# Will this change to a Trainium2 kernel pass its check?

The kernel runs 3 model parts in a row (bertl, olmo1, exaone) on the 8 cores of one Trainium2 chip. It is written with Tile and Bass and kept as a source tree under src/, which a build step joins into one file. The check builds it, runs it in the instruction-level simulator with the race detector on, and compares the outputs with a reference. The source before the change passes.

## The change

~~~diff
--- a/src/bertl/attention.py
+++ b/src/bertl/attention.py
@@ -60,16 +60,16 @@
             k.dve.tensor_scalar(p, p, stat[:, 2, u : u + 1], None, ALU.mult).then_inc(k.sem("b_scaled"))
 def act(k):
     stat = k.t["stat"]
-    for i in range(UNITS + 4):
+    for i in range(UNITS + 2):
         if i < UNITS:
             b, r = work(plan.W_ATT + i)
             k.act.wait_ge(k.sem("b_max"), i + 1)
             if i >= 4:
                 k.act.wait_ge(*filled(k, turn, plan.T_ATT + i - 4))
             k.act.activation(k.t["p"][:, i % 4, :], k.bank[b][:, :384], ACT.Exp, bias=stat[:, 0, i : i + 1], accum_out=stat[:, 1, i : i + 1]).then_inc(k.free[b])
-        if i >= 4:
-            copy_turned(k, i - 4)
-        if i in (11, UNITS + 3):
+        if i >= 2:
+            copy_turned(k, i - 2)
+        if i in (10, UNITS + 1):
             copy_mix(k, i // 12)
 def copy_turned(k, u):
     b, r = turn(plan.T_ATT + u)
--- a/src/bertl/ffn.py
+++ b/src/bertl/ffn.py
@@ -1,7 +1,7 @@
 from src.bertl import plan
 from src.bertl.config import BD, BU, OWN, PEER, TOK
 from src.common import norms
-from src.common.banks import emptied, filled, hold, keep_warm, work
+from src.common.banks import emptied, hold, keep_warm, turn, work
 from src.common.exchange import PAIR, to_peer
 from src.common.kit import ACT, ALU
 from src.common.stream import fetched, rows_view, slot
@@ -34,9 +34,9 @@
     k.pool.wait_ge(k.sem("b_h1"), 8)
     to_peer(k, k.t["h1_peer"][:].rearrange("p m c -> p (m c)"), k.t["h1"][:].rearrange("p m c -> p (m c)"), "r_b_h1")
 def down(k, who):
-    uses = [plan.L_DOWN + 2 * (who == OWN) + z for z in range(2)]
-    for u in uses:
-        b, r = hold(u)
+    ring, u = ((hold, plan.L_DOWN), (turn, plan.T_DOWN))[who]
+    for z in range(2):
+        b, r = ring(u + z)
         k.pe.wait_ge(k.free[b], r)
     for q in range(4):
         w = rows_view(slot(k, plan.N_DOWN + q), 4, 1024)
@@ -45,31 +45,31 @@
             k.pe.wait_ge(*emptied(k, work, plan.W_UP + 8 * who + 2 * q + a))
         for i in range(4):
             for m in range(8):
-                b, r = hold(uses[m // 4])
+                b, r = ring(u + m // 4)
                 mm = k.pe.matmul(k.bank[b][:, m % 4 * TOK : m % 4 * TOK + TOK], w[:, i, m * 128 : m * 128 + 128], k.t["hid"][:, who, 4 * q + i, :],
                                  start=q + i + m % 4 == 0, stop=q == 3 and i == 3 and m % 4 == 3, skip_group_check=True)
                 if q == 3 and i == 3 and m % 4 == 3:
                     mm.then_inc(k.ready[b])
         if q < 3 and who == OWN:
             mm.then_inc(k.sem("b_down_read"))
-    (send_part if who == PEER else residual)(k, uses)
-def send_part(k, uses):
-    for z, u in enumerate(uses):
-        b, r = hold(u)
+    (send_part if who == PEER else residual)(k)
+def send_part(k):
+    for z in range(2):
+        b, r = turn(plan.T_DOWN + z)
         engine = (k.act, k.dve)[z]
-        engine.wait_ge(*filled(k, hold, u))
+        engine.wait_ge(k.ready[b], r + 1)
         dst, src = k.t["y_part"][:, 4 * z : 4 * z + 4, :], k.bank[b][:, : 4 * TOK].rearrange("p (m c) -> p m c", m=4)
         copy = k.act.copy(dst, src) if z == 0 else k.dve.tensor_copy(dst, src)
         copy.then_inc(k.free[b])
-        k.pool.wait_ge(*emptied(k, hold, u))
+        k.pool.wait_ge(k.free[b], r + 1)
     to_peer(k, k.t["y_peer"][:].rearrange("p m c -> p (m c)"), k.t["y_part"][:].rearrange("p m c -> p (m c)"), "r_b_y")
     k.dve.wait_ge(k.sem("b_x1n"), 8)
     k.dve.wait_ge(k.sem("r_b_y"), PAIR)
     k.dve.tensor_tensor(k.t["x1n"][:], k.t["x1n"][:], k.t["y_peer"][:], ALU.add).then_inc(k.sem("b_x1n"))
-def residual(k, uses):
+def residual(k):
     k.dve.wait_ge(k.sem("b_x1n"), 9)
     for m in range(8):
-        b, r = hold(uses[m // 4])
+        b, r = hold(plan.L_DOWN + m // 4)
         if m % 4 == 0:
             k.dve.wait_ge(k.ready[b], r + 1)
         op = k.dve.scalar_tensor_tensor(k.t["y"][:, m, :], k.bank[b][:, m % 4 * TOK : m % 4 * TOK + TOK], k.t["b_vec"][:, BD + m : BD + m + 1],
@@ -77,6 +77,6 @@
         op.then_inc(k.free[b] if m % 4 == 3 else k.sem("b_y"))
         if m % 4 == 3:
             k.dve.wait_ge(k.sem("b_y"), m - m // 4)
-            k.dve.wait_ge(*emptied(k, hold, uses[m // 4]))
+            k.dve.wait_ge(k.free[b], r + 1)
             norms.add_tiles(k, k.t["y"][:, m - 3 : m + 1, :], k.t["fsum"][:, m // 4, :])
 
--- a/src/bertl/loads.py
+++ b/src/bertl/loads.py
@@ -16,7 +16,7 @@
     for q in range(4):
         out.append(block(k, plan.N_UP + q, w["w_up"][:, q * 512 : q * 512 + 512], 8, 512, filled(k, work, plan.W_UP + 8 + 2 * q + 1)))
     for q in range(4):
-        read = (k.sem("b_down_read"), q + 1) if q < 3 else filled(k, hold, plan.L_DOWN + 3)
+        read = (k.sem("b_down_read"), q + 1) if q < 3 else filled(k, hold, plan.L_DOWN + 1)
         out.append(block(k, plan.N_DOWN + q, w["w_down"][q * 512 : q * 512 + 512, :], 4, 1024, read))
     return out
 def fetch_block_rows(k, pid):
--- a/src/bertl/plan.py
+++ b/src/bertl/plan.py
@@ -9,12 +9,13 @@
 T_OWN = T_VEC + 1
 T_ATT = T_OWN + 1
 T_NEXT = T_ATT + 12
-T_ROWS = T_NEXT + 3
+T_DOWN = T_NEXT + 3
+T_ROWS = T_DOWN + 2
 T_END = T_ROWS + 1
 L_MIX = 0
 L_NORM_A = L_MIX + 2
 L_DOWN = L_NORM_A + 2
-L_NORM_M = L_DOWN + 4
+L_NORM_M = L_DOWN + 2
 L_END = L_NORM_M + 2
 N_QK, N_V, N_O, N_UP, N_DOWN = 0, 1, 2, 4, 8
 N_END = N_DOWN + 4
--- a/src/olmo1/oproj.py
+++ b/src/olmo1/oproj.py
@@ -15,12 +15,12 @@
     for j in range(2):
         mm = k.pe.matmul(k.bank[b], k.t["mix2"][:, j, t * 128 : t * 128 + 128], w[:, j, n * 512 : n * 512 + 512], start=j == 0, stop=j == 1)
     mm.then_inc(k.ready[b])
-    engine = (k.act, k.dve)[n % 2]
+    engine = (k.act, k.dve, k.act, k.act)[n]
     engine.wait_ge(k.ready[b], r + 1)
     if t >= 2 and n < 2:
         engine.wait_ge(k.sem(f"o_mid_sent{t - 2}"), 16)
     dst = k.t[f"part_o{t % 2}"][:, n * 512 : n * 512 + 512]
-    copy = k.act.copy(dst, k.bank[b]) if n % 2 == 0 else k.dve.tensor_copy(dst, k.bank[b])
+    copy = k.act.copy(dst, k.bank[b]) if n != 1 else k.dve.tensor_copy(dst, k.bank[b])
     copy.then_inc(k.free[b])
     if n == 3:
         send(k, t)
--- a/src/order.py
+++ b/src/order.py
@@ -14,10 +14,10 @@
 MIDDLE += [("sum", 2), ("keys", 4), ("sum", 3), ("mean", 1), ("keys", 5), ("scale", 1)] + [("keys", j) for j in range(4)]
 G = [[(z, 1, i) for z in ("gate", "up")] for i in range(8)]
 D = [[("down", t, n) for n in range(4)] for t in range(4)]
-LAST = [(z, 0, i) for i in range(8) for z in ("gate", "up")] + D[0] + D[1] + [("red", 0), ("hand_over",)] + G[0] + [("rows", 0)]
-LAST += [("project",), G[1][0], ("head_norm",), G[1][1], ("rotate",), G[2][0], ("score",), G[2][1], ("red", 1), G[3][0], ("weights",), G[3][1], ("mix3",)]
-LAST += [*G[4], ("rows", 1), ("mixed",), ("o3",), *G[5], *G[6], ("x31",), G[7][0], ("x31_norm",), G[7][1], *D[2][:2], ("gu3",), *D[2][2:], D[3][0], ("d3",)]
-LAST += [*D[3][1:3], ("red", 2), D[3][3], ("fin",), ("rows", 2), ("fin_norm",), ("red", 3), ("rows", 3), ("fin_rows",)]
+LAST = [(z, 0, i) for i in range(8) for z in ("gate", "up")] + D[0] + D[1] + [("red", 0), ("hand_over",), *G[0], ("rows", 0), *G[1]]
+LAST += [("project",), G[2][0], ("head_norm",), G[2][1], ("rotate",), G[3][0], ("score",), G[3][1], ("red", 1), G[4][0], ("weights",), G[4][1], ("mix3",)]
+LAST += [*G[5], ("rows", 1), ("mixed",), ("o3",), *G[6], *G[7], D[2][0], ("x31",), D[2][1], ("x31_norm",), D[2][2], ("gu3",), D[2][3], ("d3",), *D[3][:3]]
+LAST += [("red", 2), D[3][3], ("rows", 2), ("fin",), ("fin_norm",), ("red", 3), ("rows", 3), ("fin_rows",)]
 ORDER = MIDDLE + LAST
 USES = {"scores": (1, 0, 0), "weigh": (0, 0, 0), "turned": (0, 1, 0), "mix": (0, 0, 1), "op": (1, 0, 0), "sum": (1, 0, 0), "mean": (0, 0, 1), "scale": (0, 0, 1)}
 USES |= {"keys": (0, 1, 0), "gate": (1, 0, 0), "up": (0, 0, 0), "down": (1, 0, 0), "red": (1, 0, 0), "rows": (0, 2, 0), "hand_over": (0, 0, 0)}
~~~

## Review

The diff shortens the lag in act of src/bertl/attention.py from four units to two, while the wait on filled(turn, T_ATT + i - 4) for i >= 4 stays. Which instructions on the tensor engine and the vector engine stand between the exponentials and copy_turned, and in what order do they wait?

~~~text
$ cat -n src/bertl/attention.py | sed -n '1,80p'
1	from src.bertl import plan
2	from src.bertl.config import BV
3	from src.common.banks import emptied, filled, hold, turn, work
4	from src.common.kit import ACT, ALU, X
5	UNITS = 12
6	def where(u):
7	    return u // 6, u % 6 // 2, u % 2
8	def run(k):
9	    pe(k)
10	    dve(k)
11	    act(k)
12	def pe(k):
13	    for u in range(4):
14	        k.pe.wait_ge(*emptied(k, work, plan.W_QKV + u))
15	    for pair in range(UNITS // 2 + 2):
16	        if pair < UNITS // 2:
17	            for u in (2 * pair, 2 * pair + 1):
18	                scores(k, u)
19	        if 1 <= pair <= UNITS // 2:
20	            for u in (2 * pair - 2, 2 * pair - 1):
21	                transposes(k, u)
22	        if pair in (4, 7):
23	            mix(k, pair // 5)
24	def scores(k, u):
25	    b, r = work(plan.W_ATT + u)
26	    j, t, half = where(u)
27	    h = slice(half * 64, half * 64 + 64)
28	    k.pe.wait_ge(k.free[b], r)
29	    k.pe.matmul(k.bank[b][:, :384], k.t["q"][h, j, t * 128 : t * 128 + 128], k.t["k"][h, j, :], start=True, stop=True).then_inc(k.ready[b])
30	def transposes(k, u):
31	    b, r = turn(plan.T_ATT + u)
32	    k.pe.wait_ge(k.sem("b_scaled"), u + 1)
33	    k.pe.wait_ge(k.free[b], r)
34	    for a in range(3):
35	        mm = k.pe.matmul(k.bank[b][:, a * 128 : a * 128 + 128], k.t["p"][:, u % 4, a * 128 : a * 128 + 128], k.tab["ident"], start=True, stop=True)
36	    mm.then_inc(k.ready[b])
37	def mix(k, j):
38	    for u in (6 * j + 4, 6 * j + 5):
39	        k.pe.wait_ge(*emptied(k, turn, plan.T_ATT + u))
40	    b, r = hold(plan.L_MIX + j)
41	    k.pe.wait_ge(k.free[b], r)
42	    for a in range(3):
43	        for half in range(2):
44	            h, c = slice(half * 64, half * 64 + 64), (2 * j + half) * 64
45	            mm = k.pe.matmul(k.bank[b][h, :384], k.t["v"][:, a, c : c + 64], k.t[f"pt{j}"][:, half, a, :], start=a == 0, stop=a == 2)
46	    mm.then_inc(k.ready[b])
47	def dve(k):
48	    stat = k.t["stat"]
49	    for i in range(UNITS + 1):
50	        if i < UNITS:
51	            b, r = work(plan.W_ATT + i)
52	            k.dve.wait_ge(k.ready[b], r + 1)
53	            k.dve.tensor_reduce(stat[:, 0, i : i + 1], k.bank[b][:, :384], X, ALU.max, negate=True).then_inc(k.sem("b_max"))
54	        u = i - 1
55	        if u >= 0:
56	            k.dve.wait_ge(*emptied(k, work, plan.W_ATT + u))
57	            k.dve.reciprocal(stat[:, 2, u : u + 1], stat[:, 1, u : u + 1]).then_inc(k.sem("b_inv"))
58	            p = k.t["p"][:, u % 4, :]
59	            k.dve.wait_ge(k.sem("b_inv"), u + 1)
60	            k.dve.tensor_scalar(p, p, stat[:, 2, u : u + 1], None, ALU.mult).then_inc(k.sem("b_scaled"))
61	def act(k):
62	    stat = k.t["stat"]
63	    for i in range(UNITS + 4):
64	        if i < UNITS:
65	            b, r = work(plan.W_ATT + i)
66	            k.act.wait_ge(k.sem("b_max"), i + 1)
67	            if i >= 4:
68	                k.act.wait_ge(*filled(k, turn, plan.T_ATT + i - 4))
69	            k.act.activation(k.t["p"][:, i % 4, :], k.bank[b][:, :384], ACT.Exp, bias=stat[:, 0, i : i + 1], accum_out=stat[:, 1, i : i + 1]).then_inc(k.free[b])
70	        if i >= 4:
71	            copy_turned(k, i - 4)
72	        if i in (11, UNITS + 3):
73	            copy_mix(k, i // 12)
74	def copy_turned(k, u):
75	    b, r = turn(plan.T_ATT + u)
76	    j, t, half = where(u)
77	    k.act.wait_ge(k.ready[b], r + 1)
78	    dst, src = k.t[f"pt{j}"][:, half, :, t * 128 : t * 128 + 128], k.bank[b][:, :384].rearrange("p (a c) -> p a c", a=3)
79	    k.act.copy(dst, src).then_inc(k.free[b])
80	def copy_mix(k, j):
~~~

With the diff, act at step i needs the transposes of unit i - 2, which pe issues after the scores of the next pair; ring sizes decide whether that blocks. Ring sharing, the keep_warm banks, the ring[who] index and the later ring offsets are open hazards. What do the functions imported from src.common.banks define?

~~~text
$ grep -rnE 'def |return |keep_warm|^[A-Z_, ]+ = |for .*range|_END|OWN|bank' src/common/banks.py
2:WORK, TURN, HOLD = (0, 1, 2, 3), (4, 5), (6, 7)
3:def work(u):
4:    return WORK[u % 4], u // 4
5:def turn(u):
6:    return TURN[u % 2], u // 2
7:def hold(u):
8:    return HOLD[u % 2], u // 2
9:def place(k):
11:    k.bank = [k.psum[:, b * 512 : b * 512 + 512] for b in range(8)]
12:    k.ready = [k.sem(f"ready{b}") for b in range(8)]
13:    k.free = [k.sem(f"free{b}") for b in range(8)]
14:def half_words(k, b):
15:    return k.bank[b].bitcast(BF)
16:def keep_warm(k, b, n):
17:    for _ in range(n):
18:        k.pe.matmul(k.bank[b], k.tab["ident"], k.t["tab"][:, :512], start=True, stop=True)
19:def filled(k, ring, u):
21:    return k.ready[b], r + 1
22:def emptied(k, ring, u):
24:    return k.free[b], r + 1
~~~

The rings are work 0-3, turn 4-5, hold 6-7, each counted by use number; keep_warm writes a bank it is handed without any wait. Which bank does src/bertl/ffn.py hand to keep_warm, and which use numbers stand before and beside down there?

~~~text
$ cat -n src/bertl/ffn.py | sed -n '1,80p'
1	from src.bertl import plan
2	from src.bertl.config import BD, BU, OWN, PEER, TOK
3	from src.common import norms
4	from src.common.banks import emptied, filled, hold, keep_warm, work
5	from src.common.exchange import PAIR, to_peer
6	from src.common.kit import ACT, ALU
7	from src.common.stream import fetched, rows_view, slot
8	def up(k, who):
9	    x = k.t[("h1", "h1_peer")[who]]
10	    for q in range(4):
11	        w = rows_view(slot(k, plan.N_UP + q), 8, 512)
12	        fetched(k, k.pe, plan.N_UP + q)
13	        for a in range(2):
14	            b, r = work(plan.W_UP + 8 * who + 2 * q + a)
15	            k.pe.wait_ge(k.free[b], r)
16	            if q + a == 0:
17	                start(k, who, b)
18	            for z in range(2):
19	                i = 2 * a + z
20	                for m in range(8):
21	                    mm = k.pe.matmul(k.bank[b][:, z * TOK : z * TOK + TOK], w[:, m, i * 128 : i * 128 + 128], x[:, m, :], start=m == 0, stop=m == 7)
22	            mm.then_inc(k.ready[b])
23	            k.act.wait_ge(k.ready[b], r + 1)
24	            for z in range(2):
25	                i = 4 * q + 2 * a + z
26	                op = k.act.activation(k.t["hid"][:, who, i, :], k.bank[b][:, z * TOK : z * TOK + TOK], ACT.Gelu_apprx_tanh, bias=k.t["b_vec"][:, BU + i : BU + i + 1])
27	            op.then_inc(k.free[b])
28	def start(k, who, b):
29	    if who == PEER:
30	        k.pe.wait_ge(k.sem("r_b_h1"), PAIR)
31	        return
32	    keep_warm(k, b, 6)
33	    k.pe.wait_ge(k.sem("b_h1"), 8)
34	    k.pool.wait_ge(k.sem("b_h1"), 8)
35	    to_peer(k, k.t["h1_peer"][:].rearrange("p m c -> p (m c)"), k.t["h1"][:].rearrange("p m c -> p (m c)"), "r_b_h1")
36	def down(k, who):
37	    uses = [plan.L_DOWN + 2 * (who == OWN) + z for z in range(2)]
38	    for u in uses:
39	        b, r = hold(u)
40	        k.pe.wait_ge(k.free[b], r)
41	    for q in range(4):
42	        w = rows_view(slot(k, plan.N_DOWN + q), 4, 1024)
43	        fetched(k, k.pe, plan.N_DOWN + q)
44	        for a in range(2):
45	            k.pe.wait_ge(*emptied(k, work, plan.W_UP + 8 * who + 2 * q + a))
46	        for i in range(4):
47	            for m in range(8):
48	                b, r = hold(uses[m // 4])
49	                mm = k.pe.matmul(k.bank[b][:, m % 4 * TOK : m % 4 * TOK + TOK], w[:, i, m * 128 : m * 128 + 128], k.t["hid"][:, who, 4 * q + i, :],
50	                                 start=q + i + m % 4 == 0, stop=q == 3 and i == 3 and m % 4 == 3, skip_group_check=True)
51	                if q == 3 and i == 3 and m % 4 == 3:
52	                    mm.then_inc(k.ready[b])
53	        if q < 3 and who == OWN:
54	            mm.then_inc(k.sem("b_down_read"))
55	    (send_part if who == PEER else residual)(k, uses)
56	def send_part(k, uses):
57	    for z, u in enumerate(uses):
58	        b, r = hold(u)
59	        engine = (k.act, k.dve)[z]
60	        engine.wait_ge(*filled(k, hold, u))
61	        dst, src = k.t["y_part"][:, 4 * z : 4 * z + 4, :], k.bank[b][:, : 4 * TOK].rearrange("p (m c) -> p m c", m=4)
62	        copy = k.act.copy(dst, src) if z == 0 else k.dve.tensor_copy(dst, src)
63	        copy.then_inc(k.free[b])
64	        k.pool.wait_ge(*emptied(k, hold, u))
65	    to_peer(k, k.t["y_peer"][:].rearrange("p m c -> p (m c)"), k.t["y_part"][:].rearrange("p m c -> p (m c)"), "r_b_y")
66	    k.dve.wait_ge(k.sem("b_x1n"), 8)
67	    k.dve.wait_ge(k.sem("r_b_y"), PAIR)
68	    k.dve.tensor_tensor(k.t["x1n"][:], k.t["x1n"][:], k.t["y_peer"][:], ALU.add).then_inc(k.sem("b_x1n"))
69	def residual(k, uses):
70	    k.dve.wait_ge(k.sem("b_x1n"), 9)
71	    for m in range(8):
72	        b, r = hold(uses[m // 4])
73	        if m % 4 == 0:
74	            k.dve.wait_ge(k.ready[b], r + 1)
75	        op = k.dve.scalar_tensor_tensor(k.t["y"][:, m, :], k.bank[b][:, m % 4 * TOK : m % 4 * TOK + TOK], k.t["b_vec"][:, BD + m : BD + m + 1],
76	                                        k.t["x1n"][:, m, :], ALU.add, ALU.add)
77	        op.then_inc(k.free[b] if m % 4 == 3 else k.sem("b_y"))
78	        if m % 4 == 3:
79	            k.dve.wait_ge(k.sem("b_y"), m - m // 4)
80	            k.dve.wait_ge(*emptied(k, hold, uses[m // 4]))
~~~

The diff moves use numbers through T_DOWN, T_ROWS, T_END, L_NORM_M, L_END and picks a ring by who. Where in src are these names, keep_warm, OWN and PEER defined or used?

~~~text
$ grep -rnE '\b(T|L)_(NEXT|DOWN|ROWS|END|NORM_M|VEC|OWN|ATT)\b|keep_warm\(|\bPEER\b.*=|OWN, PEER' src
src/olmo1/plan.py:6:T_VEC = before.T_NEXT
src/olmo1/plan.py:7:T_TRIG = T_VEC + 1
src/olmo1/plan.py:8:T_END = before.T_END
src/olmo1/plan.py:9:L_NORM = before.L_END
src/olmo1/plan.py:10:L_END = L_NORM + 2
src/olmo1/fold.py:7:    k.dve.wait_ge(*emptied(k, turn, plan.T_VEC))
src/bertl/norm_m.py:9:    norms.mean(k, [k.t["fsum"][:, i, :] for i in range(2)], k.t["ones_f"][:], TOK, plan.L_NORM_M, 4)
src/bertl/norm_m.py:10:    norms.center(k, y[:], y[:], 8, TOK, plan.L_NORM_M)
src/bertl/norm_m.py:11:    norms.deviation(k, y[:], k.t["sq"][:], root, k.t["ones_h"][:, 0, :], k.t["eps"][:, EPS : EPS + 1], 8, TOK, plan.L_NORM_M + 1, 1, emptied(k, hold, plan.L_NORM_M))
src/bertl/config.py:5:OWN, PEER = 0, 1
src/bertl/rows.py:5:    b, r = turn(plan.T_ROWS)
src/bertl/rows.py:15:    b, r = turn(plan.T_ROWS)
src/bertl/turn_x.py:8:        keep_warm(k, b, (6, 2, 2)[t])
src/bertl/turn_x.py:22:    b, r = turn(plan.T_OWN)
src/bertl/turn_x.py:29:    k.dve.wait_ge(*filled(k, turn, plan.T_OWN))
src/bertl/plan.py:8:T_VEC = T_X + 3
src/bertl/plan.py:9:T_OWN = T_VEC + 1
src/bertl/plan.py:10:T_ATT = T_OWN + 1
src/bertl/plan.py:11:T_NEXT = T_ATT + 12
src/bertl/plan.py:12:T_ROWS = T_NEXT + 3
src/bertl/plan.py:13:T_END = T_ROWS + 1
src/bertl/plan.py:16:L_DOWN = L_NORM_A + 2
src/bertl/plan.py:17:L_NORM_M = L_DOWN + 4
src/bertl/plan.py:18:L_END = L_NORM_M + 2
src/bertl/attention.py:31:    b, r = turn(plan.T_ATT + u)
src/bertl/attention.py:39:        k.pe.wait_ge(*emptied(k, turn, plan.T_ATT + u))
src/bertl/attention.py:68:                k.act.wait_ge(*filled(k, turn, plan.T_ATT + i - 4))
src/bertl/attention.py:75:    b, r = turn(plan.T_ATT + u)
src/bertl/ffn.py:2:from src.bertl.config import BD, BU, OWN, PEER, TOK
src/bertl/ffn.py:32:    keep_warm(k, b, 6)
src/bertl/ffn.py:37:    uses = [plan.L_DOWN + 2 * (who == OWN) + z for z in range(2)]
src/bertl/loads.py:19:        read = (k.sem("b_down_read"), q + 1) if q < 3 else filled(k, hold, plan.L_DOWN + 3)
src/bertl/qkv.py:14:    keep_warm(k, b, 4)
src/bertl/qkv.py:34:    b, r = turn(plan.T_VEC)
src/bertl/oproj.py:21:            keep_warm(k, b, 2)
src/schedule.py:12:from src.bertl.config import OWN, PEER, VEC_ROWS
src/schedule.py:88:    constants.to_columns(k, k.t["b_raw"], k.t["b_vec"], VEC_ROWS, "b_vec_in", 160, b_plan.T_VEC)
src/schedule.py:94:    constants.to_columns(k, k.t["o_raw"], k.t["o_vec"], 32, "o_vec_in", 32, o_plan.T_VEC)
src/schedule.py:100:    for who in (OWN, PEER):
src/common/banks.py:16:def keep_warm(k, b, n):
(45 lines in all)
~~~

OWN is 0 and PEER is 1 (src/bertl/config.py:5), so ring[who] gives OWN the hold uses and PEER the turn uses; keep_warm in up writes a waited work bank. src/schedule.py:88-100 places T_VEC and the who loop. Which emission order surrounds down, the T_NEXT uses, T_ROWS and L_NORM_M?

~~~text
$ cat -n src/schedule.py | sed -n '55,134p'
55	    for arm in tc.SwitchCoreId([mybir.EngineType.SP], n=128):
56	        if arm.logical % CORES == 0:
57	            nc.sync.dma_start(out=outs[0][:, :], in_=k.dram["y0"][:, :])
58	            for t in range(4):
59	                if t == 3:
60	                    nc.sync.dma_start(out=outs[2][:, :], in_=k.t["y2_rows"][:])
61	                nc.sync.dma_start(out=outs[1][t * 128 : t * 128 + 128, :], in_=rows[t][:])
62	def body(k, pid):
63	    constants.fetch(k)
64	    constants.fetch_rows(k, k.act, k.t["b_raw"], [b_tensors(k)[n] for n in B_VECTORS], "b_vec_in")
65	    k.pool.wait_ge(k.sem("full1"), 32)
66	    constants.fetch_rows(k, k.pool, k.t["o_raw"], [o_tensors(k)[n] for n in ("g_a", "g_m")], "o_vec_in")
67	    o_loads.fetch_small(k)
68	    e_loads.fetch_small(k)
69	    loads = b_loads.weight_loads(k) + o_loads.weight_loads(k, e_loads.keys(k)) + e_loads.weight_loads(k)
70	    stream_loads(k, loads, pid)
71	    bertl(k)
72	    olmo1(k)
73	    for step in ORDER:
74	        STEPS[step[0]](k, *step[1:])
75	    end(k)
76	def stream_loads(k, loads, pid):
77	    b_loads.fetch_block_rows(k, pid)
78	    stream.issue(k, loads, 0, 2)
79	    b_loads.fetch_own_rows(k, pid)
80	    stream.issue(k, loads, 2, 10)
81	    for arrival, n in (("r_b_mix", 10), ("r_o_n", 21), ("r_o_h1", 29)):
82	        k.sp.wait_ge(k.sem(arrival), ARRIVED)
83	        stream.issue(k, loads, n, {10: 21, 21: 29, 29: len(loads)}[n])
84	def bertl(k):
85	    constants.make(k)
86	    b_turn_x.block_positions(k)
87	    b_qkv.project_qk(k)
88	    constants.to_columns(k, k.t["b_raw"], k.t["b_vec"], VEC_ROWS, "b_vec_in", 160, b_plan.T_VEC)
89	    b_qkv.project_v(k)
90	    b_qkv.copy_out(k)
91	    b_turn_x.own_positions(k)
92	    b_attention.run(k)
93	    b_oproj.exchange(k)
94	    constants.to_columns(k, k.t["o_raw"], k.t["o_vec"], 32, "o_vec_in", 32, o_plan.T_VEC)
95	    o_trig.run(k)
96	    e_setup.run(k)
97	    b_oproj.run(k)
98	    b_norm_a.run(k)
99	    o_fold.diagonals(k)
100	    for who in (OWN, PEER):
101	        b_ffn.up(k, who)
102	    for who in (PEER, OWN):
103	        b_ffn.down(k, who)
104	    b_norm_m.run(k)
105	def olmo1(k):
106	    o_handoff.run(k)
107	    b_rows.run(k)
108	    o_fold.run(k)
109	    o_qkv.run(k)
110	    b_rows.send(k)
111	STEPS = {"scores": o_attention.scores, "weigh": o_attention.weigh, "turned": o_attention.turned, "mix": o_attention.mix, "op": o_oproj.run}
112	STEPS |= {"sum": o_oproj.add_up, "mean": o_norm_m.mean, "scale": o_norm_m.scale, "keys": e_keys.run}
113	STEPS |= {"gate": o_gate_up.gate, "up": o_gate_up.up, "down": o_down.run, "red": o_reduce.run, "rows": o_reduce.rows}
114	STEPS |= {"hand_over": e_query.hand_over, "project": e_query.project, "head_norm": e_query.head_norm, "rotate": e_query.rotate}
115	STEPS |= {"score": e_softmax.score, "weights": e_softmax.weights, "mix3": e_values.mix, "mixed": e_values.mixed}
116	STEPS |= {"o3": e_out.attention_part, "x31": e_out.sum_attention, "x31_norm": e_out.after_attention, "gu3": e_ffn.run}
117	STEPS |= {"d3": e_out.ffn_part, "fin": e_out.sum_ffn, "fin_norm": e_final.run, "fin_rows": e_final.rows}
118	def end(k):
119	    k.pool.wait_ge(k.sem("sent"), SENT + 16 * 3)
120	    k.pool.wait_ge(k.sem("credits_out"), 32)
121	    for t in range(4):
122	        k.pool.wait_ge(k.sem(f"o_mid_sent{t}"), 16)
123	        k.pool.wait_ge(k.sem(f"o_sent{t}"), 16)
124	    k.pool.wait_ge(k.sem("pair_sent"), 32)
125	    rows_sent(k, 5)
126	    k.pool.sem_inc(k.sem("end"), 1)
~~~

T_VEC of olmo1, trig and setup come before down at lines 94-103, so the turn order there fits T_DOWN, and b_rows follows; the plan lines are still open. ORDER is run step by step at line 73. How does src/order.py turn USES into bank numbers, and what is the whole step list?

~~~text
$ cat -n src/order.py | sed -n '1,60p'
1	from src.olmo1 import plan
2	def attention():
3	    ops = [("op", t, n) for t in range(2) for n in range(4)]
4	    out = []
5	    for i in range(13):
6	        out += [("scores", i)] * (i < 8) + [("weigh", i - 1)] * (1 <= i < 9) + [("turned", i - 3)] * (3 <= i < 11)
7	        if i == 8:
8	            out += [("mix", 0, 0), ("mix", 0, 1)]
9	        out += ops[2 * (i - 9) : 2 * (i - 8)] if i > 8 else []
10	    return out + [("mix", 1, 0), ("mix", 1, 1)]
11	def ops(t):
12	    return [("op", t, n) for n in range(4)]
13	MIDDLE = attention() + ops(2) + ops(3) + [("sum", 0), ("sum", 1), ("mean", 0), ("keys", 6), ("keys", 7), ("scale", 0)]
14	MIDDLE += [("sum", 2), ("keys", 4), ("sum", 3), ("mean", 1), ("keys", 5), ("scale", 1)] + [("keys", j) for j in range(4)]
15	G = [[(z, 1, i) for z in ("gate", "up")] for i in range(8)]
16	D = [[("down", t, n) for n in range(4)] for t in range(4)]
17	LAST = [(z, 0, i) for i in range(8) for z in ("gate", "up")] + D[0] + D[1] + [("red", 0), ("hand_over",)] + G[0] + [("rows", 0)]
18	LAST += [("project",), G[1][0], ("head_norm",), G[1][1], ("rotate",), G[2][0], ("score",), G[2][1], ("red", 1), G[3][0], ("weights",), G[3][1], ("mix3",)]
19	LAST += [*G[4], ("rows", 1), ("mixed",), ("o3",), *G[5], *G[6], ("x31",), G[7][0], ("x31_norm",), G[7][1], *D[2][:2], ("gu3",), *D[2][2:], D[3][0], ("d3",)]
20	LAST += [*D[3][1:3], ("red", 2), D[3][3], ("fin",), ("rows", 2), ("fin_norm",), ("red", 3), ("rows", 3), ("fin_rows",)]
21	ORDER = MIDDLE + LAST
22	USES = {"scores": (1, 0, 0), "weigh": (0, 0, 0), "turned": (0, 1, 0), "mix": (0, 0, 1), "op": (1, 0, 0), "sum": (1, 0, 0), "mean": (0, 0, 1), "scale": (0, 0, 1)}
23	USES |= {"keys": (0, 1, 0), "gate": (1, 0, 0), "up": (0, 0, 0), "down": (1, 0, 0), "red": (1, 0, 0), "rows": (0, 2, 0), "hand_over": (0, 0, 0)}
24	USES |= {"project": (2, 0, 0), "head_norm": (1, 0, 0), "rotate": (1, 0, 0), "score": (1, 0, 2), "weights": (0, 1, 0), "mix3": (1, 0, 2), "mixed": (1, 0, 0)}
25	USES |= {"o3": (1, 0, 0), "x31": (1, 0, 0), "x31_norm": (1, 0, 0), "gu3": (1, 0, 0), "d3": (1, 0, 0), "fin": (1, 0, 0), "fin_norm": (1, 0, 0), "fin_rows": (0, 2, 0)}
26	BASE = {}
27	_at = (plan.W_END, plan.T_END, plan.L_END)
28	for _step in ORDER:
29	    BASE[_step] = _at
30	    _at = tuple(x + y for x, y in zip(_at, USES[_step[0]]))
31	def base(*step, ring=0):
32	    return BASE[step][ring]
~~~

The T_VEC and T_TRIG turn uses of olmo1 and the turn use of setup precede down in src/schedule.py:94-103. The plan files carry the offset T_END and L_END onward, and a fixed number there would break the rings. What do the plan lines of src/exaone, and the line using the setup use, say?

~~~text
$ grep -rnE '^[A-Z][A-Z0-9_, ]* = |^import|^from|(turn|hold)\((e_plan|plan|o_plan)\.' src/exaone
src/exaone/query.py:1:from src.common.banks import emptied, filled, work
src/exaone/query.py:2:from src.common.exchange import ARRIVED, gather
src/exaone/query.py:3:from src.common.norms import rsqrt
src/exaone/query.py:4:from src.common.kit import ACT, ALU, over_tiles
src/exaone/query.py:5:from src.common.stream import fetched, rows_view, slot
src/exaone/query.py:6:from src.exaone import plan
src/exaone/query.py:7:from src.exaone.config import EPS
src/exaone/query.py:8:from src.order import base
src/exaone/config.py:1:NAMES = "w_q w_k w_v g_qn g_kn k_past v_past w_o g_a2 w_gate w_up w_down g_m2 cos sin".split()
src/exaone/config.py:2:GA, GM = 0, 16
src/exaone/config.py:3:EPS = 1
src/exaone/config.py:4:SCALE = 0.125
src/exaone/final.py:1:from src.common.banks import emptied, half_words, turn
src/exaone/final.py:2:from src.common.kit import ALU
src/exaone/final.py:3:from src.exaone.config import GM
src/exaone/final.py:4:from src.exaone.project_out import normed
src/exaone/final.py:5:from src.order import base
src/exaone/values.py:1:from src.common.banks import emptied, filled, hold, turn, work
src/exaone/values.py:2:from src.common.kit import ALU, X, over_tiles, over_tokens
src/exaone/values.py:3:from src.common.stream import fetched, slot
src/exaone/values.py:4:from src.exaone import plan
src/exaone/values.py:5:from src.exaone.softmax import INV, NEW, col
src/exaone/values.py:6:from src.order import base
src/exaone/project_out.py:1:from src.common.banks import emptied, filled, work
src/exaone/project_out.py:2:from src.common.norms import rsqrt
src/exaone/project_out.py:3:from src.common.exchange import ARRIVED, gather
src/exaone/project_out.py:4:from src.common.kit import ACT, ALU, X, over_tiles, over_tokens
src/exaone/project_out.py:5:from src.common.stream import fetched, rows_view, slot
src/exaone/project_out.py:6:from src.exaone import plan
src/exaone/project_out.py:7:from src.exaone.config import EPS, GA
src/exaone/project_out.py:8:from src.exaone.query import rows_in
src/exaone/project_out.py:9:from src.order import base
src/exaone/setup.py:1:from src.common.banks import emptied, filled, half_words, turn, work
src/exaone/setup.py:2:from src.common.kit import ALU, over_tiles
src/exaone/setup.py:3:from src.exaone import plan
src/exaone/setup.py:4:from src.exaone.loads import SMALL
src/exaone/setup.py:9:    b, r = turn(plan.T_VEC)
src/exaone/plan.py:1:from src.bertl import plan as early
src/exaone/plan.py:2:from src.olmo1 import plan as before
src/exaone/plan.py:3:T_VEC = early.T_NEXT + 2
(71 lines in all)
~~~

src/order.py:27-31 rebuilds use numbers from the list, and src/exaone/plan.py:3 makes setup the T_NEXT + 2 use. But d3 now stands before D[3][0], where it stood after it. Which uses do the waits in src/exaone/loads.py take?

~~~text
$ grep -rnE 'base\(|wait_ge\(k\.sem|gather\(|block\(|fetched\(|^def ' src/exaone/loads.py
9:def cache(k, n, past, release):
16:def keys(k):
17:    return cache(k, before.N_KEYS, tensors(k)["k_past"], [filled(k, turn, base("keys", j, ring=1)) for j in (3, 5)])
18:def weight_loads(k):
20:    out = [block(k, plan.N_Q, w["w_q"], 16, 256, None)]
24:    out.append(block(k, plan.N_O, w["w_o"], 2, 2048, None))
27:            out.append(block(k, plan.N_GU + 2 * q + z, w[n][:, q * 256 : q * 256 + 256], 16, 256, None))
29:        out.append(block(k, plan.N_DOWN + i, w["w_down"][i * 256 : i * 256 + 256, :], 2, 2048, None))
31:def fetch_small(k):
~~~

src/order.py:15-20 orders the last steps. The moved d3 and gu3 need weights, and the stream reuses slots. Which step's use number releases each slot in src, as shown by lines using base with a literal step name?

~~~text
$ grep -rnE 'base\("(gate|up|down|red|rows|op|gu3|d3|o3|x31|fin|mix3|score|project|head_norm|rotate|weights|mixed|hand_over|x31_norm|fin_norm|fin_rows)"' src
src/olmo1/down.py:7:    b, r = work(base("down", t, n))
src/olmo1/down.py:11:            k.pe.wait_ge(*emptied(k, work, base("gate", t // 2, kk)))
src/olmo1/down.py:28:        k.pool.wait_ge(*emptied(k, work, base("down", t, n)))
src/olmo1/reduce.py:6:    b, r = work(base("red", t))
src/olmo1/reduce.py:16:        k.pool.wait_ge(*filled(k, work, base("red", t)))
src/olmo1/reduce.py:19:    k.pe.wait_ge(*emptied(k, work, base("red", t)))
src/olmo1/reduce.py:22:        u = base("rows", t, ring=1) + z
src/olmo1/loads.py:11:    out.append(block(k, plan.N_O, w["w_o"], 2, 2048, filled(k, work, base("op", 3, 3))))
src/olmo1/loads.py:14:            out.append(block(k, plan.N_GU + 2 * q + z, w[n][:, q * 256 : q * 256 + 256], 16, 256, filled(k, work, base("gate", 1, 2 * q + 1))))
src/olmo1/loads.py:16:        out.append(block(k, plan.N_DOWN + i, w["w_down"][i * 256 : i * 256 + 256, :], 2, 2048, filled(k, work, base("down", 3, 3))))
src/olmo1/gate_up.py:8:    b, r = work(base("gate", half, i))
src/olmo1/gate_up.py:22:    b, r = work(base("gate", half, i))
src/olmo1/gate_up.py:28:        k.act.wait_ge(*emptied(k, work, base("gate", (n - 2) // 8, (n - 2) % 8)))
src/olmo1/oproj.py:8:    b, r = work(base("op", t, n))
src/olmo1/oproj.py:29:        k.pool.wait_ge(*emptied(k, work, base("op", t, n)))
src/exaone/query.py:10:    k.pool.wait_ge(*emptied(k, work, base("red", 0)))
src/exaone/query.py:15:    x, u = rows_in(k), base("project")
src/exaone/query.py:44:    b, r = work(base("head_norm"))
src/exaone/query.py:45:    k.act.wait_ge(*emptied(k, work, base("project")))
src/exaone/query.py:54:    b, r = work(base("rotate"))
src/exaone/query.py:66:    k.dve.wait_ge(*emptied(k, work, base("rotate")))
src/exaone/final.py:13:        u = base("fin_rows", ring=1) + z
src/exaone/final.py:25:        k.pool.wait_ge(*emptied(k, turn, base("fin_rows", ring=1) + z))
src/exaone/values.py:8:    u = base("mix3", ring=2)
src/exaone/values.py:9:    k.pe.wait_ge(*emptied(k, turn, base("weights", ring=1)))
src/exaone/values.py:10:    k.pe.wait_ge(*emptied(k, work, base("project") + 1))
src/exaone/values.py:11:    b, r = work(base("mix3"))
src/exaone/values.py:30:    b, r = work(base("mix3"))
src/exaone/values.py:34:    k.dve.wait_ge(*emptied(k, work, base("mix3")))
src/exaone/values.py:38:    b, r = work(base("mixed"))
src/exaone/project_out.py:26:    k.pe.wait_ge(*emptied(k, work, base("mixed")))
src/exaone/project_out.py:29:    k.pe.wait_ge(*emptied(k, work, base("gu3")))
src/exaone/ffn.py:7:    b, r = work(base("gu3"))
src/exaone/softmax.py:9:    u = base("score", ring=2)
src/exaone/softmax.py:11:    b, r = work(base("score"))
src/exaone/softmax.py:20:    new, rn = work(base("score"))
src/exaone/softmax.py:33:    k.dve.wait_ge(*emptied(k, work, base("score")))
src/exaone/softmax.py:38:    b, r = turn(base("weights", ring=1))
src/exaone/softmax.py:39:    u = base("score", ring=2)
~~~

In src/exaone/loads.py the block calls shown carry None and the k_past loads are released on keys 3 and 5; in src/olmo1/loads.py the releases shown are op(3,3), gate(1,odd) and down(3,3), none moved behind a new reader. src/olmo1/oproj.py:29 has pool wait on emptied uses, and n = 3 leaves dve. Which n does that wait cover?

~~~text
$ grep -rnE '^def .*|for n in|for z in|engine|k\.(act|dve|pool)\.|pe\.wait_ge|part_o|sent' src/olmo1/oproj.py
7:def run(k, t, n):
12:            k.pe.wait_ge(*emptied(k, hold, base("mix", t // 2, j, ring=2)))
13:    k.pe.wait_ge(k.free[b], r)
18:    engine = (k.act, k.dve)[n % 2]
19:    engine.wait_ge(k.ready[b], r + 1)
21:        engine.wait_ge(k.sem(f"o_mid_sent{t - 2}"), 16)
22:    dst = k.t[f"part_o{t % 2}"][:, n * 512 : n * 512 + 512]
23:    copy = k.act.copy(dst, k.bank[b]) if n % 2 == 0 else k.dve.tensor_copy(dst, k.bank[b])
27:def send(k, t):
28:    for n in range(4):
29:        k.pool.wait_ge(*emptied(k, work, base("op", t, n)))
30:    scatter(k, k.t[f"recv_o{t}"][:], k.t[f"part_o{t % 2}"][:], f"r_o_mid{t}", "R (S c) f -> S (R c) f", sent=f"o_mid_sent{t}")
31:def add_up(k, t):
33:    k.pe.wait_ge(k.sem(f"r_o_mid{t}"), ARRIVED)
34:    k.pe.wait_ge(k.free[b], r)
38:    k.dve.wait_ge(k.ready[b], r + 1)
41:    k.dve.tensor_tensor(k.t["x2"][:, :, t * 16 : t * 16 + 16].rearrange("p (z m) c -> p z m c", z=2), ps, res, ALU.add).then_inc(k.free[b])
~~~

Lines 27-30 of src/olmo1/oproj.py wait for emptied of n from 0 to 3, so pool covers the moved copy, and act n = 0 takes the o_mid_sent wait first. D[2] now starts before x31 and rows 2 before fin. Which send waits and shared tiles do down, gate_up and reduce show?

~~~text
$ grep -rnE 'o_sent|rows_sent|part_d|part_|base\("(down|gate|red|rows)"|k\.t\[f?"(hid|recv|gate|up|g|h|act|prod|row)|r_o_(out|d|down|sum)|silu|Silu' src/olmo1
src/olmo1/norm_m.py:23:    k.dve.tensor_tensor(k.t["hb"][:, half], c, over_tiles(root[:, 1, :32], 16), ALU.mult).then_inc(k.sem("o_hb"))
src/olmo1/norm_m.py:25:    gather(k, k.t["ht"][:, half].rearrange("p s m c -> p s (m c)"), k.t["hb"][:, half].rearrange("p m c -> p (m c)"), f"r_o_h{half}", "R p f -> S p R f")
src/olmo1/down.py:7:    b, r = work(base("down", t, n))
src/olmo1/down.py:11:            k.pe.wait_ge(*emptied(k, work, base("gate", t // 2, kk)))
src/olmo1/down.py:15:        mm = k.pe.matmul(k.bank[b], k.t["hid2"][:, kk, t % 2 * 128 : t % 2 * 128 + 128], w[:, kk % 2, n * 512 : n * 512 + 512], start=kk == 0, stop=kk == 7)
src/olmo1/down.py:20:        engine.wait_ge(k.sem(f"o_sent{t - 1}"), 16)
src/olmo1/down.py:28:        k.pool.wait_ge(*emptied(k, work, base("down", t, n)))
src/olmo1/down.py:33:    scatter(k, k.t["recv"][:, t % 2, :], k.t["part"][:], f"r_o_part{t}", "R (S c) f -> S (R c) f", sent=f"o_sent{t}")
src/olmo1/reduce.py:6:    b, r = work(base("red", t))
src/olmo1/reduce.py:10:        mm = k.pe.matmul(k.bank[b][:, m * 16 : m * 16 + 16], k.t["recv"][:, t % 2, m * 128 : m * 128 + 128], k.tab["sum16"], start=True, stop=True)
src/olmo1/reduce.py:16:        k.pool.wait_ge(*filled(k, work, base("red", t)))
src/olmo1/reduce.py:19:    k.pe.wait_ge(*emptied(k, work, base("red", t)))
src/olmo1/reduce.py:20:    dst = k.t[f"rows{t}"][:16, :]
src/olmo1/reduce.py:22:        u = base("rows", t, ring=1) + z
src/olmo1/reduce.py:34:    to_rank0(k, lambda rank: k.t[f"rows{t}"][16 * rank : 16 * rank + 16, :], dst, f"r_y1_{t}")
src/olmo1/loads.py:14:            out.append(block(k, plan.N_GU + 2 * q + z, w[n][:, q * 256 : q * 256 + 256], 16, 256, filled(k, work, base("gate", 1, 2 * q + 1))))
src/olmo1/loads.py:16:        out.append(block(k, plan.N_DOWN + i, w["w_down"][i * 256 : i * 256 + 256, :], 2, 2048, filled(k, work, base("down", 3, 3))))
src/olmo1/gate_up.py:8:    b, r = work(base("gate", half, i))
src/olmo1/gate_up.py:14:    x = k.t["ht"][:, half].rearrange("p s m (t c) -> p m t s c", t=2)
src/olmo1/gate_up.py:22:    b, r = work(base("gate", half, i))
src/olmo1/gate_up.py:28:        k.act.wait_ge(*emptied(k, work, base("gate", (n - 2) // 8, (n - 2) % 8)))
src/olmo1/gate_up.py:29:    k.act.activation(k.t["gate"][:, n % 2, :], ps[:, :256], ACT.Silu).then_inc(k.sem("o_gate"))
src/olmo1/gate_up.py:33:    k.dve.tensor_tensor(k.t["hid2"][:, i, :], k.t["gate"][:, n % 2, :], ps[:, 256:], ALU.mult).then_inc(k.free[b])
src/olmo1/oproj.py:22:    dst = k.t[f"part_o{t % 2}"][:, n * 512 : n * 512 + 512]
src/olmo1/oproj.py:30:    scatter(k, k.t[f"recv_o{t}"][:], k.t[f"part_o{t % 2}"][:], f"r_o_mid{t}", "R (S c) f -> S (R c) f", sent=f"o_mid_sent{t}")
src/olmo1/oproj.py:36:        mm = k.pe.matmul(k.bank[b][:, m * 16 : m * 16 + 16], k.t[f"recv_o{t}"][:, m * 128 : m * 128 + 128], k.tab["sum16"], start=True, stop=True)
~~~

For the exaone steps that move against G and D, such as x31, gu3 and d3, which semaphore waits, remote arrivals and sends appear in src/exaone?

~~~text
$ grep -rnE '(pe|act|dve|pool|engine)\.wait_ge\((k\.sem|\*rows)|gather\(k|scatter\(|rows_sent|rows_in\(|part_' src/exaone
src/exaone/query.py:11:    gather(k, k.t["x3e"][:], k.t["y1t"][:, 0].rearrange("p m c -> p (m c)"), "r_e_x", "R p f -> S p R f")
src/exaone/query.py:12:def rows_in(k):
src/exaone/query.py:15:    x, u = rows_in(k), base("project")
src/exaone/query.py:17:    k.pe.wait_ge(k.sem("r_e_x"), ARRIVED)
src/exaone/query.py:35:    k.dve.wait_ge(k.sem("e_qf"), 1)
src/exaone/query.py:47:    k.pe.wait_ge(k.sem("e_sq"), 1)
src/exaone/query.py:51:    k.dve.wait_ge(k.sem("e_root"), 1)
src/exaone/query.py:56:    k.pe.wait_ge(k.sem("e_turn"), 7)
src/exaone/query.py:57:    k.pe.wait_ge(k.sem("e_qf"), 2)
src/exaone/final.py:8:    k.dve.wait_ge(k.sem("e_x31"), 2)
src/exaone/final.py:11:    k.pe.wait_ge(k.sem("e_y2"), 1)
src/exaone/values.py:31:    k.dve.wait_ge(k.sem("e_mix"), 1)
src/exaone/values.py:35:    k.dve.wait_ge(k.sem("e_soft"), 4)
src/exaone/values.py:39:    k.pe.wait_ge(k.sem("e_mix"), 2)
src/exaone/project_out.py:24:    gather(k, every[:], out[:], arrival, "R p f -> S p R f")
src/exaone/project_out.py:35:    k.pe.wait_ge(k.sem(arrival), ARRIVED)
src/exaone/project_out.py:42:    k.dve.wait_ge(k.sem("e_rms"), 2 * nth + 1)
src/exaone/project_out.py:50:    k.pe.wait_ge(k.sem("e_rms"), 2 * nth + 2)
src/exaone/project_out.py:54:    k.dve.wait_ge(k.sem("e_root"), nth + 2)
src/exaone/project_out.py:58:    k.dve.wait_ge(k.sem("e_t3"), nth + 1)
src/exaone/project_out.py:65:    k.dve.tensor_tensor(k.t["x31b"][:], k.t["t3"][:], rows_in(k), ALU.add).then_inc(k.sem("e_x31"))
src/exaone/project_out.py:66:    k.dve.tensor_tensor(k.t["x31"][:], k.t["t3"][:], rows_in(k), ALU.add).then_inc(k.sem("e_x31"))
src/exaone/setup.py:11:    k.pe.wait_ge(k.sem("e_small_in"), SMALL)
src/exaone/setup.py:22:    k.dve.wait_ge(k.sem("e_small_in"), SMALL)
src/exaone/ffn.py:8:    k.pe.wait_ge(k.sem("e_x31"), 1)
src/exaone/ffn.py:23:    k.dve.wait_ge(k.sem("e_gate"), 1)
src/exaone/softmax.py:10:    k.pe.wait_ge(k.sem("e_qp"), 2)
src/exaone/softmax.py:25:    k.dve.wait_ge(k.sem("e_soft"), 1)
src/exaone/softmax.py:28:    k.act.wait_ge(k.sem("e_soft"), 2)
src/exaone/softmax.py:35:    k.dve.wait_ge(k.sem("e_soft"), 3)
src/exaone/keys.py:19:        engine.wait_ge(k.sem("o_mid_sent3"), 16)
~~~

Those lines show r_e_x awaited by PE in project and the arrival awaited by PE in project_out; the listing before them shows down's scatter into recv t % 2, which red reads, and r_o_part names that differ per t. Most of down.py lines 17-32 and SBUF placement were not read and stay open. Does the check of the changed kernel agree with a pass?

## Verdict

1. Attention: ACT step i now needs transposes of unit i - 2. PE issues them after the scores of the next pair (attention.py:15-21); those scores need work banks freed four uses earlier, the transposes turn banks freed two uses earlier. From unit 4 on, both frees come from earlier ACT steps, so no cycle appears. mix(0) needs copy 5, at step 7; copy_mix(0) stands at step 10. The p wait stays.
2. Peer down moves from hold to turn. OWN = 0, PEER = 1 select the rings correctly. T_NEXT's three uses precede down and T_ROWS follows (schedule.py:94-107). PE waits for free, and each copy increments it once. Both later bases move by two, keeping bank parity. L_DOWN + 1 is the final OWN use, still after PEER.
3. oproj n = 3 on ACT follows n = 0, which takes the o_mid_sent wait; pool waits for all four copies (oproj.py:28-29).
4. Order: recv[:, t % 2] is the greatest risk. D[2] follows project's r_e_x wait, whose gather follows red 0; D[3] follows x31's arrival wait, whose gather follows red 1. hid2 is rewritten after D[1], and D[2] follows G[7]. D[2][3] precedes D[3][0], so o_sent2 can arrive. Slot releases gate(1, odd) precede gu3, and d3 likely needs no down(3,3).
5. Open: most of down.py:17-32 and SBUF placement were not read; weighed as likely unchanged. The outcome is likely a pass.

Forecast: passes.

## The check

~~~text
tile_stack_bertl_olmo1_exaone.py: 47 modules, 1784 lines
Relative error of output 0 in the simulator: 2.945e-03
Relative error of output 1 in the simulator: 5.687e-03
Relative error of output 2 in the simulator: 8.551e-03
1 passed
~~~

## What the pass rests on

The kernel passes with relative errors 2.945e-03, 5.687e-03 and 8.551e-03, which agrees with the forecast. The unread lines of src/olmo1/down.py decide whether recv is guarded by a wait of its own or by the place of x31 and project in the order. What does pool wait for before scatter, and how is the single part tile guarded?

~~~text
$ cat -n src/olmo1/down.py | sed -n '1,40p'
1	from src.common.banks import emptied, work
2	from src.common.exchange import CREDIT, SENT, scatter
3	from src.common.stream import fetched, rows_view, slot
4	from src.olmo1 import plan
5	from src.order import base
6	def run(k, t, n):
7	    b, r = work(base("down", t, n))
8	    k.pe.wait_ge(k.free[b], r)
9	    for kk in range(8):
10	        if n == 0 and t % 2 == 0:
11	            k.pe.wait_ge(*emptied(k, work, base("gate", t // 2, kk)))
12	        if n == 0 and kk % 2 == 0:
13	            fetched(k, k.pe, plan.N_DOWN + kk // 2)
14	        w = rows_view(slot(k, plan.N_DOWN + kk // 2), 2, 2048)
15	        mm = k.pe.matmul(k.bank[b], k.t["hid2"][:, kk, t % 2 * 128 : t % 2 * 128 + 128], w[:, kk % 2, n * 512 : n * 512 + 512], start=kk == 0, stop=kk == 7)
16	    mm.then_inc(k.ready[b])
17	    engine = (k.act, k.dve)[n % 2]
18	    engine.wait_ge(k.ready[b], r + 1)
19	    if t >= 1 and n < 2:
20	        engine.wait_ge(k.sem(f"o_sent{t - 1}"), 16)
21	    dst = k.t["part"][:, n * 512 : n * 512 + 512]
22	    copy = k.act.copy(dst, k.bank[b]) if n % 2 == 0 else k.dve.tensor_copy(dst, k.bank[b])
23	    copy.then_inc(k.free[b])
24	    if n == 3:
25	        send(k, t)
26	def send(k, t):
27	    for n in range(4):
28	        k.pool.wait_ge(*emptied(k, work, base("down", t, n)))
29	    if t == 0:
30	        k.pool.wait_ge(k.sem("sent"), SENT)
31	    if t >= 2:
32	        k.pool.wait_ge(k.sem(f"r_o_credit{t - 2}"), CREDIT)
33	    scatter(k, k.t["recv"][:, t % 2, :], k.t["part"][:], f"r_o_part{t}", "R (S c) f -> S (R c) f", sent=f"o_sent{t}")
~~~

In src/olmo1/reduce.py:16 pool waits for the red use before something not yet printed, perhaps a credit to the senders. What does reduce do after that wait, and in what order do its engines release recv and the turn banks?

~~~text
$ cat -n src/olmo1/reduce.py | sed -n '1,40p'
1	from src.common.banks import emptied, filled, half_words, turn, work
2	from src.common.exchange import ARRIVED, give_credit, to_rank0
3	from src.common.kit import ALU
4	from src.order import base
5	def run(k, t):
6	    b, r = work(base("red", t))
7	    k.pe.wait_ge(k.sem(f"r_o_part{t}"), ARRIVED)
8	    k.pe.wait_ge(k.free[b], r)
9	    for m in range(16):
10	        mm = k.pe.matmul(k.bank[b][:, m * 16 : m * 16 + 16], k.t["recv"][:, t % 2, m * 128 : m * 128 + 128], k.tab["sum16"], start=True, stop=True)
11	    mm.then_inc(k.ready[b])
12	    k.dve.wait_ge(k.ready[b], r + 1)
13	    ps = k.bank[b][:, :256].rearrange("p (m c) -> p m c", m=16)
14	    k.dve.tensor_tensor(k.t["y1t"][:, t], ps, k.t["x2"][:, :, t * 16 : t * 16 + 16], ALU.add).then_inc(k.free[b])
15	    if t < 2:
16	        k.pool.wait_ge(*filled(k, work, base("red", t)))
17	        give_credit(k, f"r_o_credit{t}")
18	def rows(k, t):
19	    k.pe.wait_ge(*emptied(k, work, base("red", t)))
20	    dst = k.t[f"rows{t}"][:16, :]
21	    for z in range(2):
22	        u = base("rows", t, ring=1) + z
23	        b, r = turn(u)
24	        k.pe.wait_ge(k.free[b], r)
25	        for m in range(8):
26	            last = k.pe.transpose(half_words(k, b)[:16, m * 128 : m * 128 + 128], k.t["y1t"][:, t, 8 * z + m, :], k.tab["ident"])
27	        last.then_inc(k.ready[b])
28	        engine = (k.act, k.dve)[z]
29	        engine.wait_ge(*filled(k, turn, u))
30	        out, src = dst[:, z * 1024 : z * 1024 + 1024], half_words(k, b)[:16, :]
31	        copy = k.act.copy(out, src) if z == 0 else k.dve.tensor_copy(out, src)
32	        copy.then_inc(k.free[b])
33	        k.pool.wait_ge(*emptied(k, turn, u))
34	    to_rank0(k, lambda rank: k.t[f"rows{t}"][16 * rank : 16 * rank + 16, :], dst, f"r_y1_{t}")
~~~

Pool waits for all four copies of down before scatter, and at t >= 2 for r_o_credit too, so recv does not rest on x31. PE at n = 0 of even t waits for each gate use of its half to be emptied (down.py:10-11), and D[2][0] stands straight after G[7], before the change and with it. Which instructions in gate_up empty that use, and in which step are they issued?

~~~text
$ cat -n src/olmo1/gate_up.py | sed -n '1,36p'
1	from src.common.banks import emptied, work
2	from src.common.exchange import ARRIVED
3	from src.common.kit import ACT, ALU
4	from src.common.stream import fetched, rows_view, slot
5	from src.olmo1 import plan
6	from src.order import base
7	def gate(k, half, i):
8	    b, r = work(base("gate", half, i))
9	    k.pe.wait_ge(k.free[b], r)
10	    if i == 0:
11	        k.pe.wait_ge(k.sem(f"r_o_h{half}"), ARRIVED)
12	    project(k, half, i, 0, k.bank[b])
13	def project(k, half, i, z, ps):
14	    x = k.t["ht"][:, half].rearrange("p s m (t c) -> p m t s c", t=2)
15	    n = plan.N_GU + i // 2 * 2 + z
16	    fetched(k, k.pe, n)
17	    w = rows_view(slot(k, n), 16, 256)
18	    for m in range(16):
19	        mm = k.pe.matmul(ps[:, z * 256 : z * 256 + 256], w[:, m, i % 2 * 128 : i % 2 * 128 + 128], x[:, m], start=m == 0, stop=m == 15)
20	    return mm
21	def up(k, half, i):
22	    b, r = work(base("gate", half, i))
23	    ps = k.bank[b]
24	    project(k, half, i, 1, ps).then_inc(k.ready[b])
25	    n = half * 8 + i
26	    k.act.wait_ge(k.ready[b], r + 1)
27	    if n >= 2:
28	        k.act.wait_ge(*emptied(k, work, base("gate", (n - 2) // 8, (n - 2) % 8)))
29	    k.act.activation(k.t["gate"][:, n % 2, :], ps[:, :256], ACT.Silu).then_inc(k.sem("o_gate"))
30	    if n == 0:
31	        k.dve.wait_ge(k.sem("o_mid_sent2"), 16)
32	    k.dve.wait_ge(k.sem("o_gate"), n + 1)
33	    k.dve.tensor_tensor(k.t["hid2"][:, i, :], k.t["gate"][:, n % 2, :], ps[:, 256:], ALU.mult).then_inc(k.free[b])
~~~

The waits of down are known, and the order of the changed kernel lists D[2][0] after G[7]. How does the line of src/order.py that carries D[2][0] read?

~~~text
$ grep -rnE 'G\[7\]|D\[2\]\[0\]' src/order.py
19:LAST += [*G[5], ("rows", 1), ("mixed",), ("o3",), *G[6], *G[7], D[2][0], ("x31",), D[2][1], ("x31_norm",), D[2][2], ("gu3",), D[2][3], ("d3",), *D[3][:3]]
~~~

up(1, 7) holds the last matmul on the bank of gate(1, 7), its ready increment, and the DVE product that writes hid2 and increments free; D[2][0] on PE waits for that free. Both are PE instructions in list order. Does the run stop when D[2][0] is issued between the two halves of G[7]?

D[2][0] stands directly after G[7] before the change and with it, and the order of these two steps guards PE's wait for emptied(gate, 1, 7) at src/olmo1/down.py:11. That free count comes from the DVE product at gate_up.py:33, which depends on the ready increment of PE's up matmuls at line 24. Placing D[2][0] before up(1, 7) puts the wait ahead of those matmuls on the same in-order engine. PE then waits for its own later instruction, and the kernel should deadlock.

~~~diff
--- a/src/order.py
+++ b/src/order.py
@@ -16,7 +16,7 @@
 D = [[("down", t, n) for n in range(4)] for t in range(4)]
 LAST = [(z, 0, i) for i in range(8) for z in ("gate", "up")] + D[0] + D[1] + [("red", 0), ("hand_over",), *G[0], ("rows", 0), *G[1]]
 LAST += [("project",), G[2][0], ("head_norm",), G[2][1], ("rotate",), G[3][0], ("score",), G[3][1], ("red", 1), G[4][0], ("weights",), G[4][1], ("mix3",)]
-LAST += [*G[5], ("rows", 1), ("mixed",), ("o3",), *G[6], *G[7], D[2][0], ("x31",), D[2][1], ("x31_norm",), D[2][2], ("gu3",), D[2][3], ("d3",), *D[3][:3]]
+LAST += [*G[5], ("rows", 1), ("mixed",), ("o3",), *G[6], G[7][0], D[2][0], G[7][1], ("x31",), D[2][1], ("x31_norm",), D[2][2], ("gu3",), D[2][3], ("d3",), *D[3][:3]]
 LAST += [("red", 2), D[3][3], ("rows", 2), ("fin",), ("fin_norm",), ("red", 3), ("rows", 3), ("fin_rows",)]
 ORDER = MIDDLE + LAST
 USES = {"scores": (1, 0, 0), "weigh": (0, 0, 0), "turned": (0, 1, 0), "mix": (0, 0, 1), "op": (1, 0, 0), "sum": (1, 0, 0), "mean": (0, 0, 1), "scale": (0, 0, 1)}
~~~

A deadlock is likely: PE waits in D[2][0] for the free count of the gate(1, 7) bank, which only follows PE's later up(1, 7) matmuls. The message likely names a free semaphore if the run, not the build, finds it.

~~~text
tile_stack_bertl_olmo1_exaone.py: 47 modules, 1784 lines
E   concourse.bass_interp.DeadlockException: Deadlock detected!
Core 2 deadlocked waiting for Sem111 (free2), sem=32 is_ge 33 in I-5479
Core 2 deadlocked waiting for Sem102 (ready1), sem=32 is_ge 33 in I-374
Core 2 deadlocked waiting for Sem103 (ready2), sem=32 is_ge 33 in I-5252
Core 2 deadlocked waiting for Sem189 (o_gate), sem=15 is_ge 16 in I-5275
Core 2 deadlocked waiting for Sem110 (free1), sem=32 is_ge 33 in I-5250
(cores stuck: [0, 1, 2, 3, 4, 5, 6, 7]; every core's waits and its program are in check.log)
1 failed
~~~

## Why

In src/order.py, before the change and with it, D[2][0] stands directly after up(1, 7); the change moves both ahead of x31. PE's wait in src/olmo1/down.py:11 on the free count of gate(1, 7) thus follows the up matmuls, which lead through ACT's Silu to the DVE product that increments it (gate_up.py:24-33). With D[2][0] between gate(1, 7) and up(1, 7), that wait stood ahead of PE's own up matmuls and the run deadlocked: free1 stood at 32 of 33, and o_gate at 15 of 16, the count DVE awaits for up(1, 7). The changed kernel passed, but no run isolates its bertl, oproj or other order edits. In these runs, D[2][0] after up(1, 7) held, and D[2][0] between gate(1, 7) and up(1, 7) deadlocked.

Read before the verdict: src/bertl/attention.py:1-80, src/bertl/ffn.py:1-80, src/schedule.py:55-134, src/order.py:1-60.
